# Will this change to a Trainium2 kernel pass its check?

The kernel runs 3 model parts in a row (unet, rnnt, qwen05) on the 8 cores of one Trainium2 chip. It is written with Tile and Bass and kept as a source tree under src/, which a build step joins into one file. The check builds it, runs it in the instruction-level simulator with the race detector on, and compares the outputs with a reference. The source before the change passes.

## The change

~~~diff
--- a/src/common/arena.py
+++ b/src/common/arena.py
@@ -12,7 +12,7 @@
     "qwen first": (15.25, 22.5),
     "rnnt weights": (27.5, 109),
     "unet gathers": (54, 62),
-    "unet convs": (62, 67),
+    "unet convs": (62, 68.5),
     "qwen weights 1": (27.5, 70.5),
     "qwen half 0": (70.75, 97.75),
     "qwen shared": (97.75, 109),
--- a/src/common/exchange.py
+++ b/src/common/exchange.py
@@ -1,20 +1,31 @@
 from contextlib import contextmanager
 GROUPS = [list(range(8))]
+RING = 8
 class Exchange:
     def __init__(self, k):
-        self.k, self.used = k, 0
+        self.k, self.used, self.sent = k, 0, []
     @contextmanager
-    def open(self, outs, sems):
-        with self.k.tc.collective(replica_groups=GROUPS, shared_outs=[t[:] for t in outs], sems=sems) as self.cc:
+    def open(self, outs, moves):
+        with self.k.tc.collective(replica_groups=GROUPS, shared_outs=[t[:] for t in outs], sems=RING + moves) as self.cc:
             yield
-        assert self.used == sems, self.used
+            for i in range(max(0, len(self.sent) - RING), len(self.sent)):
+                self.read(i)
+        assert self.used == moves, self.used
+    def read(self, i):
+        self.cc.wait_inc(self.cc.sems[i % RING], self.k.nc.gpsimd.remote_dma_broadcast_local_sem_inc, acquire_for_writing=[self.sent[i]], block_collective=True)
+    def send(self, dst, src, sem, pattern):
+        if len(self.sent) >= RING:
+            self.read(len(self.sent) - RING)
+        local = self.cc.sems[len(self.sent) % RING]
+        self.sent.append(src)
+        return self.cc.remote_dma_broadcast_einops(dst, src, remote_sem=sem, local_sem=local, **pattern)
     def gather(self, out, in_, pattern, hold=False):
         self.move([(out, in_)], hold, repeat=pattern)
     def scatter(self, out, in_, pattern):
         self.move([(out, in_)], rearrange=pattern)
     def move(self, moves, hold=False, **pattern):
-        sem = self.cc.sems[self.used]
+        sem = self.cc.sems[RING + self.used]
         self.used += 1
-        count = sum(self.cc.remote_dma_broadcast_einops(dst, src, remote_sem=sem, **pattern) for dst, src in moves)
+        count = sum(self.send(dst, src, sem, pattern) for dst, src in moves)
         self.cc.wait_inc(sem, count, acquire=[dst for dst, _ in moves], block_collective=hold)
 
--- a/src/common/groupnorm.py
+++ b/src/common/groupnorm.py
@@ -5,7 +5,7 @@
 def stats(k, s, parts, t):
     for i, part in enumerate(parts):
         s.dve.up(k.nc.vector.bn_stats(out=t.stats[:, i, :], in_=part))
-def run(k, s, parts, outs, t, gain, bias, func, bank, pending=None):
+def run(k, s, parts, h, outs, t, gain, bias, func, bank, pending=None):
     nc, v, w, dve = k.nc, k.nc.vector, t.w, s.dve
     def then(inst):
         dve.wait(dve, dve.up(inst))
@@ -31,5 +31,5 @@
     s.act.wait(dve, n)
     for part, out in zip(parts, outs):
         n = s.act.up(nc.scalar.activation(out=out, in_=part, func=func, scale=scale, bias=shift))
-    s.finished(s.act, n, t.h)
+    s.finished(s.act, n, h)
 
--- a/src/common/stream.py
+++ b/src/common/stream.py
@@ -1,5 +1,5 @@
 from typing import NamedTuple
-RING = 12
+RING = 4
 class Load(NamedTuple):
     tensor: object
     out: object
@@ -14,17 +14,18 @@
     def open(self, inst):
         inst.then_inc(self.gate, 1)
         self.opened += 1
-    def send(self, loads):
+    def send(self, groups):
         done, counts = {}, {}
         with self.tc.tile_critical(done=done):
             if self.opened:
                 self.queue.wait_ge(self.gate, self.opened)
-            for load in loads:
+            for group in groups:
                 sem = self.ring[self.turn % RING]
                 self.turn += 1
                 if counts.get(sem):
                     self.queue.wait_ge(sem, counts[sem])
-                self.queue.dma_start(out=load.out, in_=load.source).then_inc(sem, 16)
-                counts[sem] = counts.get(sem, 0) + 16
-                done.setdefault((sem, counts[sem]), []).append(load.tensor[:])
+                for load in group:
+                    self.queue.dma_start(out=load.out, in_=load.source).then_inc(sem, 16)
+                counts[sem] = counts.get(sem, 0) + 16 * len(group)
+                done[(sem, counts[sem])] = [t[:] for t in {load.tensor.name: load.tensor for load in group}.values()]
 
--- a/src/qwen05/load.py
+++ b/src/qwen05/load.py
@@ -8,15 +8,15 @@
     for j in range(2):
         loads.append(Load(w.q, w.q[:, :, j * 64 : j * 64 + 64], ins["w_q"][i].rearrange(TILES, p=128)[:, :, bass.ds(heads(k) * 64 + 448 * j, 64)]))
     loads += [whole(w.k, ins["w_k"][i].rearrange(TILES, p=128)), whole(w.v, ins["w_v"][i].rearrange(TILES, p=128))]
+    out = []
     for j in range(2):
-        loads.append(Load(w.o, w.o[64 * j : 64 * j + 64, :, :], ins["w_o"][i, 448 * j : 448 * j + 448, :].rearrange("(r d) c -> d r c", d=64)))
-    return loads
+        out.append(Load(w.o, w.o[64 * j : 64 * j + 64, :, :], ins["w_o"][i, 448 * j : 448 * j + 448, :].rearrange("(r d) c -> d r c", d=64)))
+    return [loads, out]
 def mlp(k, w, i):
     ins = k.group("qwen05_")
-    loads = [whole(t, ins[n][i].rearrange(TILES, p=128)) for t, n in ((w.gate, "w_gate"), (w.up, "w_up"))]
-    loads.append(Load(w.down, w.down[:, 0:4, :], ins["w_down"][i, 0:512, :].rearrange("(m p) c -> p m c", p=128)))
-    loads.append(Load(w.down, w.down[0:96, 4, :], ins["w_down"][i, 512:608, :]))
-    return loads
+    groups = [[whole(t, ins[n][i].rearrange(TILES, p=128))] for t, n in ((w.gate, "w_gate"), (w.up, "w_up"))]
+    first = Load(w.down, w.down[:, 0:4, :], ins["w_down"][i, 0:512, :].rearrange("(m p) c -> p m c", p=128))
+    return groups + [[first, Load(w.down, w.down[0:96, 4, :], ins["w_down"][i, 512:608, :])]]
 def vectors(k, p):
     ins, loads = k.group("qwen05_"), []
     for i in range(2):
@@ -26,5 +26,5 @@
         loads.append(Load(p.bv, p.bv[:, i, :], ins["b_v"][i].partition_broadcast(128)))
     for n, (name, i) in enumerate((("g_a", 0), ("g_m", 0), ("g_a", 1), ("g_m", 1))):
         loads.append(Load(p.gains, p.gains[:, n, :], ins[name][i].partition_broadcast(32)))
-    return loads + [whole(t, ins[n][:, :].rearrange("(i p) c -> p i c", p=128)) for t, n in zip(p.angles, ("cos", "sin"))]
+    return [loads + [whole(t, ins[n][:, :].rearrange("(i p) c -> p i c", p=128)) for t, n in zip(p.angles, ("cos", "sin"))]]
 
--- a/src/rnnt/load.py
+++ b/src/rnnt/load.py
@@ -11,10 +11,10 @@
     for i, n in enumerate(("b_o", "b_mdown")):
         loads.append(Load(p.bias, p.bias[:, i, :], ins[n][:].partition_broadcast(64)))
     loads += [whole(t, ins[n][:, :]) for t, n in zip(p.hc, ("h0", "c0"))]
-    return loads + matrix(p.w_in, ins["w_in"])
+    return [loads, matrix(p.w_in, ins["w_in"])]
 def second(k, p):
-    return matrix(p.w_back, k.group("rnnt_")["w_back"])
+    return [matrix(p.w_back, k.group("rnnt_")["w_back"])]
 def third(k, p):
     ins = k.group("rnnt_")
-    return [x for w, n in ((p.w_o, "w_o"), (p.w_up, "w_mup"), (p.w_down, "w_mdown")) for x in matrix(w, ins[n])]
+    return [matrix(w, ins[n]) for w, n in ((p.w_o, "w_o"), (p.w_up, "w_mup"), (p.w_down, "w_mdown"))]
 
--- a/src/unet/heads.py
+++ b/src/unet/heads.py
@@ -7,11 +7,11 @@
 def items(p):
     own = [item(p, p.q[:, t * 128 : t * 128 + 128], p.k, 0, p.mix[t][:]) for t in range(6)]
     rows = [slice(j * cf.HEAD, (j + 1) * cf.HEAD) for j in range(2)]
-    return own + [item(p, p.q2[x, :], p.k2[x, :], cf.HEAD * (j + 1), p.mix2[:, x]) for j, x in enumerate(rows)]
+    return own + [item(p, p.q2[x, :], p.k2[x, :], cf.HEAD * (j + 1), p.last[:, x]) for j, x in enumerate(rows)]
 def run(k, p):
     pairs = k.arena.pairs
     pe = [p.q, p.k, p.q2, p.k2, p.v, k.c.ident, *p.p, *p.pt, *pairs]
-    with order.section(k, pe=pe, act=[*pairs[:3], p.soft, *p.p, *p.pt], dve=[*pairs, p.soft, *p.pt, p.mix2]) as s:
+    with order.section(k, pe=pe, act=[*pairs[:3], p.soft, *p.p, *p.pt], dve=[*pairs, p.soft, *p.pt, p.last]) as s:
         counts = attend.run(k, s, items(p), p.p, p.pt, p.soft, None)
         for t in range(6):
             s.finished(s.dve, counts[t], p.mix[t])
--- a/src/unet/leave.py
+++ b/src/unet/leave.py
@@ -4,10 +4,10 @@
 from src.unet import config as cf
 def run(k, p):
     nc, banks, pairs = k.nc, k.arena.banks, k.arena.pairs
-    pe, n = [p.mixes, p.mix2, p.mixt, p.wo, p.y, k.c.ident, *pairs[:2]], cf.MINE
+    pe, n = [p.mixes, p.last, p.mixt, p.wo, p.y, k.c.ident, *pairs[:2]], cf.MINE
     with order.section(k, pe=pe, dve=[p.mixt, p.resid, p.y, p.yrows, *pairs[:2]]) as s:
         pairs_of_heads = [p.mixes[:, 2 * r : 2 * r + 2, :].rearrange("t r d -> t (r d)") for r in range(4)]
-        s.dve.wait(s.pe, s.pe.up(turn.blocks(k, banks(0), [*pairs_of_heads, p.mix2[:]], n)))
+        s.dve.wait(s.pe, s.pe.up(turn.blocks(k, banks(0), [*pairs_of_heads, p.last[:]], n)))
         s.pe.wait(s.dve, s.dve.up(nc.vector.tensor_copy(p.mixt[:].rearrange("p r t -> p (r t)"), turn.view(banks(0), 128, 5 * n))))
         for m in range(5):
             mm = matmul.accumulate(k, banks(2)[:, m * n : m * n + n], ((p.wo[:, r, m * 128 : m * 128 + 128], p.mixt[:, r, :]) for r in range(5)))
--- a/src/unet/load.py
+++ b/src/unet/load.py
@@ -4,12 +4,11 @@
 TILES = "(p k) c -> p k c"
 def first(k, p):
     ins = k.group("unet_")
-    loads = [whole(p.xs, ins["x"][:, :].rearrange("(n p) c -> p n c", n=6))]
-    for i, n in enumerate(cf.GAINS):
-        loads.append(Load(p.rows, p.rows[i : i + 1, :], ins[n][0:1, :] if n == "time" else ins[n][:].unsqueeze(0)))
-    return loads + [whole(p.w1, ins["w_c1"][:, :, :].rearrange("j (p k) c -> p j k c", k=cf.KT))]
+    rows = [Load(p.rows, p.rows[i : i + 1, :], ins[n][0:1, :] if n == "time" else ins[n][:].unsqueeze(0)) for i, n in enumerate(cf.GAINS)]
+    x = whole(p.xs, ins["x"][:, :].rearrange("(n p) c -> p n c", n=6))
+    return [[x], rows, [whole(p.w1, ins["w_c1"][:, :, :].rearrange("j (p k) c -> p j k c", k=cf.KT))]]
 def second(k, p):
-    return [whole(p.w2, k.group("unet_")["w_c2"][:, :, :].rearrange("j (p k) c -> p j k c", k=cf.KT))]
+    return [[whole(p.w2, k.group("unet_")["w_c2"][:, :, :].rearrange("j (p k) c -> p j k c", k=cf.KT))]]
 def third(k, p):
     ins = k.group("unet_")
     own, last = bass.ds(k.pid * cf.HEAD, cf.HEAD), slice(cf.LAST, cf.C)
@@ -18,8 +17,9 @@
     loads.append(Load(p.bv, p.bv[:, 0:64], ins["b_v"][own].partition_broadcast(128)))
     loads.append(Load(p.bv, p.bv[:, 64:192], ins["b_v"][last].partition_broadcast(128)))
     parts = ((p.wqk, 0, "w_q", own), (p.wqk, 64, "w_k", own), (p.wk2, 0, "w_k", last), (p.wq2, 0, "w_q", last), (p.wv, 0, "w_v", own), (p.wv, 64, "w_v", last))
+    weights = []
     for w, at, n, cols in parts:
         src = ins[n][:, :].rearrange(TILES, k=cf.KT)[:, :, cols]
-        loads.append(Load(w, w[:, :, at : at + src.shape[-1]], src))
-    return loads + [whole(p.wo, ins["w_o"][:, :].rearrange("(r p) c -> p r c", p=128))]
+        weights.append(Load(w, w[:, :, at : at + src.shape[-1]], src))
+    return [loads, weights, [whole(p.wo, ins["w_o"][:, :].rearrange("(r p) c -> p r c", p=128))]]
 
--- a/src/unet/norms.py
+++ b/src/unet/norms.py
@@ -12,7 +12,7 @@
     return [pair[0:80, b, 0 : cf.HALF] for b in range(2)]
 def send(k, p, n):
     for t, out in enumerate(p.every[n % 2]):
-        k.x.gather(out[:], p.h[t :: cf.KT, :], "R p t -> S (R p) t")
+        k.x.gather(out[:], p.h[n % 2][t :: cf.KT, :], "R p t -> S (R p) t")
     fill.run(k, k.arena.pairs[3], p.xs, cf.FILL[n])
 def open_section(k, p, source, turned=()):
     small = [*p.norm, k.arena.pairs[3], k.c.groups, k.c.centers]
@@ -24,14 +24,14 @@
         groupnorm.stats(k, s, halves(ps), p)
         s.dve.wait(s.dve, columns.to_columns(k, s, p.cols[:], p.rows[:], 7))
         s.dve.up(k.nc.vector.tensor_add(p.pend[:], p.col["b_c1c"], p.col["time"]))
-        groupnorm.run(k, s, halves(ps), halves(p.h), p, p.col["g_r1"], p.col["b_r1"], ACTF.Silu, 7)
+        groupnorm.run(k, s, halves(ps), p.h[0], halves(p.h[0]), p, p.col["g_r1"], p.col["b_r1"], ACTF.Silu, 7)
     send(k, p, 0)
     with order.section(k, dve=[pair, p.x]) as s:
         s.dve.up(k.nc.vector.tensor_copy(p.x[:], ps))
 def second(k, p, pair):
     with open_section(k, p, [pair, p.pend]) as s:
         groupnorm.stats(k, s, banks(pair), p)
-        groupnorm.run(k, s, banks(pair), halves(p.h), p, p.col["g_r2"], p.col["b_r2"], ACTF.Silu, 7, pending=p.pend[:])
+        groupnorm.run(k, s, banks(pair), p.h[1], halves(p.h[1]), p, p.col["g_r2"], p.col["b_r2"], ACTF.Silu, 7, pending=p.pend[:])
     send(k, p, 1)
 def third(k, p, pair):
     with open_section(k, p, [p.x, pair, p.res]) as s:
@@ -39,7 +39,7 @@
             s.dve.up(k.nc.vector.scalar_tensor_tensor(out=part, in0=conv, scalar=p.col["b_c2c"], in1=part, op0=ALU.add, op1=ALU.add))
         s.dve.own()
         groupnorm.stats(k, s, halves(p.x), p)
-        groupnorm.run(k, s, halves(p.x), halves(p.h), p, p.col["g_at"], p.col["b_at"], ACTF.Identity, 7)
+        groupnorm.run(k, s, halves(p.x), p.h[0], halves(p.h[0]), p, p.col["g_at"], p.col["b_at"], ACTF.Identity, 7)
         s.act.up(k.nc.scalar.activation(
             out=p.res[:].rearrange("c r (n s) -> c n r s", s=16), in_=p.x[:].rearrange("c (n r s) -> c n r s", n=6, s=16),
             func=ACTF.Identity, bias=p.col["b_o"], scale=1.0))
--- a/src/unet/plan.py
+++ b/src/unet/plan.py
@@ -9,6 +9,7 @@
         self.y, self.yrows = put("u_y", [128, 5, 96], BF16), put("u_yrows", [96, 640], BF16)
         put = k.arena.region("unet convs")
         self.w1, self.w2 = put("u_w1", [128, 3, 5, 80], BF16), put("u_w2", [128, 3, 5, 80], BF16)
+        second = put("u_h1", [80, 768], BF16)
         put = k.arena.region("unet work")
         self.xs = put("u_xs", [128, 6, 80], BF16)
         self.rows = put("u_rows", [len(cf.GAINS), 80], BF16)
@@ -17,7 +18,7 @@
         self.bq8, self.pend = put("u_bq8", [128, 2], F32), put("u_pend", [80, 1], F32)
         self.stats, self.w = put("u_stats", [80, 2, 6], F32), put("u_w", [80, 8], F32)
         self.x = put("u_x", [80, 768], F32)
-        self.h = put("u_h", [80, 768], BF16)
+        self.h = [put("u_h0", [80, 768], BF16), second]
         gathers = (put, k.arena.region("unet gathers"))
         self.every = [[place(f"u_every{n}{t}", [128, 768], BF16) for t in range(5)] for n, place in enumerate(gathers)]
         self.res = put("u_res", [80, 8, 96], F32)
@@ -27,7 +28,7 @@
         self.p = [put(f"u_p{i}", [128, 768], BF16) for i in range(2)]
         self.pt = [put(f"u_pt{i}", [128, 768], BF16) for i in range(2)]
         self.soft = put("u_soft", [128, 8, 4], F32)
-        self.mix, self.mix2 = [put(f"u_mix{t}", [128, 64], BF16) for t in range(6)], put("u_mix2", [96, 128], BF16)
+        self.mix, self.last = [put(f"u_mix{t}", [128, 64], BF16) for t in range(6)], put("u_last", [96, 128], BF16)
         self.mixes, self.mixt = put("u_mixes", [96, 8, 64], BF16), put("u_mixt", [128, 5, 96], BF16)
         self.resid = put("u_resid", [128, 5, 96], F32)
         self.slots = k.arena.region("unet slots")("u_slots", [96, 8, 640], BF16)
~~~

## Review

The change moves the unet convs boundary to 68.5, adds a ring of local semaphores to the exchange and groups the stream's loads. Which regions does src/common/arena.py declare, and how does it place tiles in them?

~~~text
$ cat -n src/common/arena.py | sed -n '1,70p'
1	from concourse import mybir
2	F32, BF16 = mybir.dt.float32, mybir.dt.bfloat16
3	BYTES = {F32: 4, BF16: 2}
4	BANK = 512
5	KB = 1024
6	SIZE = 207 * KB + 512
7	REGIONS = {
8	    "consts": (0, 1.75),
9	    "tables": (1.75, 12.5),
10	    "unet weights": (12.5, 27.5),
11	    "rnnt rows": (12.5, 15.25),
12	    "qwen first": (15.25, 22.5),
13	    "rnnt weights": (27.5, 109),
14	    "unet gathers": (54, 62),
15	    "unet convs": (62, 67),
16	    "qwen weights 1": (27.5, 70.5),
17	    "qwen half 0": (70.75, 97.75),
18	    "qwen shared": (97.75, 109),
19	    "qwen half 1": (109, 141.5),
20	    "unet work": (109, 145.5),
21	    "rnnt work": (109, 141.5),
22	    "rnnt vectors": (145.5, 151.5),
23	    "rnnt slots": (141.5, 151.75),
24	    "unet slots": (151.75, 161.75),
25	    "qwen weights 0": (162, 205),
26	    "angles": (205, 207.5),
27	    "qwen slots": (162, 190),
28	}
29	class Arena:
30	    def __init__(self, tc):
31	        self.nc = tc.nc
32	        self.slab = self.nc.alloc_sbuf_tensor("arena", [128, SIZE], mybir.dt.uint8)
33	        self.base = self.nc.sbuf_base - SIZE
34	        self.pairs = [self.nc.alloc_psum_tensor(f"banks{i}", [128, 2, BANK], F32) for i in range(4)]
35	    def banks(self, n):
36	        return self.pairs[n // 2][:, n % 2, :]
37	    def region(self, name):
38	        return Region(self, *(int(kb * KB) for kb in REGIONS[name]))
39	class Region:
40	    def __init__(self, arena, at, end):
41	        self.arena, self.at, self.end = arena, at, end
42	    def __call__(self, name, shape, dtype):
43	        size = BYTES[dtype]
44	        for n in shape[1:]:
45	            size *= n
46	        at, self.at = self.at, self.at + -(-size // 32) * 32
47	        assert at % 32 == 0 and self.at <= self.end, (name, self.at / KB, self.end / KB)
48	        return self.arena.nc.alloc_sbuf_tensor_at(name, list(shape), dtype, offset=self.arena.base + at)
~~~

The file lists the regions in kilobytes and bumps each tile by 32 byte steps: unet convs from 62 lies inside rnnt weights, 27.5 to 109, and qwen weights 1, 27.5 to 70.5, so the order of the loads decides the hazard. Which files does the source tree hold?

~~~text
$ wc -l src/*
    1 src/NAME
  206 src/build.py
   48 src/common/arena.py
   64 src/common/attend.py
    6 src/common/columns.py
   21 src/common/consts.py
   19 src/common/exchange.py
    8 src/common/fill.py
   34 src/common/groupnorm.py
   22 src/common/kernel.py
    7 src/common/matmul.py
   31 src/common/order.py
    3 src/common/roots.py
   29 src/common/stream.py
    9 src/common/turn.py
    6 src/main.py
   13 src/qwen05/columns.py
   12 src/qwen05/config.py
   12 src/qwen05/down.py
    2 src/qwen05/finish.py
   16 src/qwen05/fold.py
   24 src/qwen05/heads.py
   53 src/qwen05/layer.py
   29 src/qwen05/load.py
   17 src/qwen05/mixed.py
   43 src/qwen05/norm.py
   51 src/qwen05/plan.py
   28 src/qwen05/project.py
   37 src/qwen05/tables.py
   22 src/qwen05/up.py
   13 src/rnnt/config.py
   25 src/rnnt/down.py
   19 src/rnnt/drive.py
   11 src/rnnt/first.py
   21 src/rnnt/layer.py
   19 src/rnnt/load.py
   46 src/rnnt/lstm.py
   33 src/rnnt/plan.py
   24 src/rnnt/project.py
   28 src/rnnt/up.py
   51 src/schedule.py
   18 src/shards.py
   10 src/unet/config.py
   14 src/unet/conv.py
    6 src/unet/enter.py
   18 src/unet/heads.py
   23 src/unet/layer.py
   22 src/unet/leave.py
   24 src/unet/load.py
   48 src/unet/norms.py
   37 src/unet/plan.py
   50 src/unet/project.py
 1433 total
~~~

The listing shows src/schedule.py with 51 lines. Where does the schedule create the plans, open the exchange, and send each group of loads?

~~~text
$ cat -n src/schedule.py | sed -n '1,51p'
1	from src.common.kernel import Kernel
2	from src.qwen05 import layer as qwen_layer
3	from src.qwen05 import load as qwen_load
4	from src.qwen05 import plan as qwen_plan
5	from src.qwen05 import tables as qwen_tables
6	from src.rnnt import layer as rnnt_layer
7	from src.rnnt import load as rnnt_load
8	from src.rnnt import plan as rnnt_plan
9	from src.unet import layer as unet_layer
10	from src.unet import load as unet_load
11	from src.unet import plan as unet_plan
12	MOVES = 49
13	def run(tc, ins, outs):
14	    k = Kernel(tc, ins, outs)
15	    u, r, q = unet_plan.Plan(k), rnnt_plan.Plan(k), qwen_plan.Plan(k)
16	    w = [qwen_plan.Weights(k, i) for i in range(2)]
17	    send = k.stream.send
18	    def in_unet(stage):
19	        if stage == "conv1":
20	            send(unet_load.second(k, u))
21	            qwen_tables.fixed(k, q)
22	        elif stage == "conv2":
23	            send(unet_load.third(k, u) + qwen_load.vectors(k, q))
24	        elif stage == "heads":
25	            qwen_tables.loaded(k, q)
26	        elif stage == "project":
27	            send(rnnt_load.first(k, r) + rnnt_load.second(k, r))
28	    def in_qwen(i, stage):
29	        if i == 0 and stage == "columns":
30	            rnnt_layer.send(k, r)
31	        elif i == 0 and stage == "first":
32	            send(qwen_load.attention(k, w[1], 1))
33	            k.store(1, r.slots, range(4))
34	        elif i == 0 and stage == "second":
35	            send(qwen_load.mlp(k, w[1], 1)[:1])
36	        elif i == 0 and stage == "third":
37	            send(qwen_load.mlp(k, w[1], 1)[1:])
38	    with tc.manual_schedule(), k.x.open(u.shared + r.shared + q.shared, MOVES):
39	        send(unet_load.first(k, u))
40	        k.table("Silu")
41	        unet_layer.run(k, u, in_unet)
42	        send(rnnt_load.third(k, r))
43	        k.table("Sigmoid")
44	        rnnt_layer.steps(k, r, u.y, u.yrows)
45	        k.table("Exp")
46	        send(qwen_load.attention(k, w[0], 0))
47	        k.store(0, u.slots, range(6))
48	        rnnt_layer.mlp(k, r, q.halves, lambda: send(qwen_load.mlp(k, w[0], 0)))
49	        qwen_layer.run(k, q, w, r.sums, in_qwen)
50	        for h in q.halves:
51	            k.store(2, h.slots, h.tiles)
~~~

The schedule creates all plans first, sends unet first, second, third with vectors, then rnnt first and second, then rnnt third, with 49 moves in one collective. In which library file is the function remote_dma_broadcast_einops or the argument shared_outs defined?

~~~text
$ grep -rnE 'def remote_dma_broadcast_einops|shared_outs:|def collective\b|def tile_critical|class .*Collective' lib/concourse
(library or docs, not printed)
~~~

The grep pointed to tile.py line 603 for the collective's context, 952 for its broadcast method and 2266 for the opening method. Which sources does src send, and in which files?

~~~text
$ grep -rnE 'k\.x\.|\.(gather|scatter|move)\(|x\.open' src
src/qwen05/down.py:12:    k.x.scatter(h.parts[i][:], h.part[i][:], "R (S s) c -> S (R s) c")
src/qwen05/norm.py:34:        k.x.gather(out[:], h.h[16 * i : 16 * i + 16, :], "R s c -> S (R s) c")
src/qwen05/finish.py:2:    k.x.gather(h.slots[:], h.h[:], "R t c -> S t R c")
src/qwen05/heads.py:24:    k.x.move([(h.mixes[16 * t : 16 * t + 16, :, :], h.mix[t][:]) for t in (1, 0)], rearrange="R (S s) d -> S s R d")
src/schedule.py:38:    with tc.manual_schedule(), k.x.open(u.shared + r.shared + q.shared, MOVES):
src/common/exchange.py:12:        self.move([(out, in_)], hold, repeat=pattern)
src/common/exchange.py:14:        self.move([(out, in_)], rearrange=pattern)
src/rnnt/down.py:25:    k.x.gather(p.slots[:], p.yout[:], "R t c -> S t R c")
src/unet/leave.py:22:    k.x.gather(p.slots[:], p.yrows[:], "R t c -> S t R c", hold=True)
src/unet/heads.py:18:    k.x.move([(p.mixes[16 * t : 16 * t + 16, :, :], p.mix[t][:]) for t in range(6)], rearrange="R (S s) d -> S s R d")
src/unet/norms.py:15:        k.x.gather(out[:], p.h[t :: cf.KT, :], "R p t -> S (R p) t")
src/unet/norms.py:47:    k.x.scatter(p.resid_d[:, :], p.res[:], "R c S t -> S (R c) t")
~~~

The grep lists nine senders: src/unet/norms.py lines 15 and 47, src/unet/heads.py, src/unet/leave.py, src/rnnt/down.py and four in qwen05. Third rewrites h[0] after ten sends. What does the documentation of the class from line 603 of tile.py require of a kernel that names a local semaphore before it rewrites a send's source?

~~~text
$ cat -n lib/concourse/tile.py | sed -n '622,684p'
(library or docs, not printed)
~~~

The class documentation says Tile tracks nothing about such a send's completion, so writes traced ahead of its wait stand unguarded unless other signals order them. Sends 5 to 9 read h[1] under rnnt weights. In which order does src/unet/layer.py run the stages, and where does it open the stream's gate?

~~~text
$ cat -n src/unet/layer.py | sed -n '1,23p'
1	from src.unet import conv
2	from src.unet import enter
3	from src.unet import heads
4	from src.unet import leave
5	from src.unet import norms
6	from src.unet import project
7	def run(k, p, during):
8	    pairs = k.arena.pairs
9	    enter.run(k, p)
10	    norms.first(k, p)
11	    conv.run(k, p.w1, p.every[0], pairs[0])
12	    during("conv1")
13	    norms.second(k, p, pairs[0])
14	    conv.run(k, p.w2, p.every[1], pairs[1])
15	    during("conv2")
16	    norms.third(k, p, pairs[1])
17	    k.table("Exp")
18	    project.run(k, p)
19	    during("project")
20	    heads.run(k, p)
21	    during("heads")
22	    leave.run(k, p)
23	    leave.send(k, p)
~~~

The layer calls during(project) after third and project.run and ahead of heads, and no gate appears there. By then sends 0 to 15 stand traced (five, five, five and the scatter), so the ring's waits reach 7 and 8 and 9 stay open. Which rnnt tile covers u_h1's bytes?

~~~text
$ cat -n src/rnnt/plan.py | sed -n '1,33p'
1	from src.common.arena import BF16, F32
2	from src.rnnt.config import VECTORS
3	COUNT = sum(n for _, n in VECTORS)
4	class Plan:
5	    def __init__(self, k):
6	        put = k.arena.region("rnnt weights")
7	        self.w_in, self.w_back = put("r_win", [128, 5, 2560], BF16), put("r_wback", [128, 5, 2560], BF16)
8	        self.w_o = put("r_wo", [128, 5, 640], BF16)
9	        self.w_up, self.w_down = put("r_wup", [128, 5, 1280], BF16), put("r_wdown", [128, 10, 640], BF16)
10	        put = k.arena.region("rnnt vectors")
11	        self.rows, self.cols = put("r_rows", [COUNT, 128], BF16), put("r_cols", [128, COUNT], F32)
12	        self.bias = put("r_bias", [64, 2, 640], BF16)
13	        self.hc = [put("r_h0", [16, 640], BF16), put("r_c0", [16, 640], BF16)]
14	        put = k.arena.region("rnnt rows")
15	        self.yrows, self.yout = put("r_yrows", [64, 640], BF16), put("r_yout", [64, 640], BF16)
16	        put = k.arena.region("rnnt work")
17	        self.state0, self.cell = put("r_state0", [128, 80], BF16), put("r_cell", [128, 80], F32)
18	        self.drive = put("r_drive", [128, 4, 20, 16], F32)
19	        self.sig, self.sigo = put("r_sig", [128, 160], F32), put("r_sigo", [128, 80], F32)
20	        self.cand, self.out = put("r_cand", [128, 80], F32), put("r_out", [128, 80], F32)
21	        self.fc, self.ig = put("r_fc", [128, 80], F32), put("r_ig", [128, 80], F32)
22	        self.trail = put("r_trail", [128, 5, 64], BF16)
23	        self.xb, self.x1 = put("r_xb", [64, 2, 320], F32), put("r_x1", [64, 2, 320], F32)
24	        self.stats, self.mv, self.w = put("r_stats", [64, 2, 6], F32), put("r_mv", [64, 2], F32), put("r_w", [64, 4], F32)
25	        self.sums = put("r_sums", [64, 2], F32)
26	        self.hn, self.h = put("r_hn", [64, 640], BF16), put("r_h", [128, 5, 64], BF16)
27	        self.hid = put("r_hid", [128, 10, 64], BF16)
28	        self.slots = k.arena.region("rnnt slots")("r_slots", [64, 8, 640], BF16)
29	        self.shared = [self.slots]
30	        at, self.col = 0, {}
31	        for name, n in VECTORS:
32	            self.col[name] = self.cols[:, at : at + n]
33	            at += n
~~~

By rnnt/plan.py lines 6 and 7, r_wback follows r_win: 28160 plus 25600 gives 53760, and 79360 is its end, so its load covers u_h1 at 68288 to 69824. At the gate, its send waits for the counts opened before. Does src/unet/project.py, which the layer runs ahead of during(project), open the stream's gate, and had the matmul that opens it waited for the third gather's arrivals before it?

~~~text
$ cat -n src/unet/project.py | sed -n '1,50p'
1	from concourse import bass, mybir
2	from src.common import columns
3	from src.common import matmul
4	from src.common import order
5	from src.unet import config as cf
6	ALU, ACTF = mybir.AluOpType, mybir.ActivationFunctionType
7	TWO = "p (b c) -> p b c"
8	def own_positions(k, s, p, every):
9	    pid = k.nc.gpsimd.partition_id()
10	    for t in range(cf.KT):
11	        src = every[t][:].rearrange("p (n r s) -> p n r s", r=8, s=16)[:, :, bass.ds(pid, 1), :]
12	        s.pool.up(k.nc.gpsimd.tensor_copy(p.mine[:, t, :].rearrange("p (n r s) -> p n r s", r=1, s=16), src))
13	def run(k, p):
14	    nc, v, pairs, every = k.nc, k.nc.vector, k.arena.pairs, p.every[0]
15	    pe = [p.qrows, k.c.ident, p.wqk, p.wk2, p.wq2, p.wv, p.mine, *every, *pairs]
16	    act = [pairs[0], pairs[1], pairs[3], p.q, p.q2, p.k2, p.bq8, p.qcols]
17	    with order.section(k, pe=pe, act=act, dve=[pairs[0], *pairs[2:], p.k, p.v, p.qcols, p.bq8, p.bv], pool=[p.mine, *every]) as s:
18	        turned = columns.to_columns(k, s, p.qcols[:], p.qrows[:], 7)
19	        s.dve.wait(s.dve, turned)
20	        v.tensor_scalar_mul(p.bq8[0:64, 0:1], p.qcols[0:64, 0:1], 0.125)
21	        s.act.wait(s.dve, s.dve.up(v.tensor_scalar_mul(p.bq8[:, 1:2], p.qcols[:, 2:3], 0.125)))
22	        own_positions(k, s, p, every)
23	        for t in range(cf.KT):
24	            for w, pair in ((p.wqk, pairs[0]), (p.wk2, pairs[1])):
25	                for b in range(2):
26	                    mm = nc.tensor.matmul(pair[:, b, 0 : cf.HALF], lhsT=w[:, t, :], rhs=every[t][:, b * cf.HALF : (b + 1) * cf.HALF], start=t == 0, stop=t == cf.KT - 1)
27	                    if pair is pairs[0] and t == b == 0:
28	                        k.stream.open(mm)
29	                if t == cf.KT - 1:
30	                    s.pe.up(mm)
31	        own, both = s.pe.n - 1, s.pe.n
32	        s.act.wait(s.pe, own)
33	        s.act.up(nc.scalar.activation(out=p.q[:].rearrange(TWO, b=2), in_=pairs[0][0:64, :, 0 : cf.HALF], func=ACTF.Identity, scale=0.125, bias=p.bq8[0:64, 0:1]))
34	        s.dve.wait(s.pe, own)
35	        s.dve.up(v.tensor_scalar(out=p.k[:].rearrange(TWO, b=2), in0=pairs[0][64:128, :, 0 : cf.HALF], scalar1=p.qcols[64:128, 0:1], scalar2=None, op0=ALU.add))
36	        s.act.wait(s.pe, both)
37	        s.act.up(nc.scalar.activation(out=p.k2[:].rearrange(TWO, b=2), in_=pairs[1][:, :, 0 : cf.HALF], func=ACTF.Identity, scale=1.0, bias=p.qcols[:, 1:2]))
38	        for b in range(3):
39	            ps = k.arena.banks(4 + b)
40	            for r in range(2):
41	                at = (2 * b + r) * 128
42	                mm = matmul.accumulate(k, ps[:, r * 192 : r * 192 + 192], ((every[t][:, at : at + 128], p.wv[:, t, :]) for t in range(cf.KT)))
43	            s.dve.wait(s.pe, s.pe.up(mm))
44	            s.dve.up(v.tensor_tensor(
45	                out=p.v[:, 2 * b : 2 * b + 2, :], in0=ps[:, 0 : cf.HALF].rearrange("p (r c) -> p r c", r=2), in1=p.bv[:].unsqueeze(1).broadcast_to([128, 2, 192]), op=ALU.add))
46	        ps = k.arena.banks(7)[:, 0 : cf.MINE]
47	        s.pe.wait(s.pool, s.pool.n)
48	        s.pe.wait(s.dve, turned)
49	        s.act.wait(s.pe, s.pe.up(matmul.accumulate(k, ps, ((p.wq2[:, t, :], p.mine[:, t, :]) for t in range(cf.KT)))))
50	        s.act.up(nc.scalar.activation(out=p.q2[:], in_=ps, func=ACTF.Identity, scale=0.125, bias=p.bq8[:, 1:2]))
~~~

project.py line 15 lists the tiles of every[0] for PE, and line 28 opens the gate from the first matmul of the loop at line 23, so the third gather likely precedes r_wback. Still open are res (send 15) and mix (sends 16 to 21), whose waits come eight sends later. At which offsets do they lie in unet work?

~~~text
$ cat -n src/unet/plan.py | sed -n '1,37p'
1	from src.common.arena import BF16, F32
2	from src.unet import config as cf
3	class Plan:
4	    def __init__(self, k):
5	        put = k.arena.region("unet weights")
6	        self.wqk, self.wk2, self.wq2 = (put(f"u_w{n}", [128, 5, 128], BF16) for n in ("qk", "k2", "q2"))
7	        self.wv, self.bv = put("u_wv", [128, 5, 192], BF16), put("u_bv", [128, 192], BF16)
8	        self.wo = put("u_wo", [128, 5, 640], BF16)
9	        self.y, self.yrows = put("u_y", [128, 5, 96], BF16), put("u_yrows", [96, 640], BF16)
10	        put = k.arena.region("unet convs")
11	        self.w1, self.w2 = put("u_w1", [128, 3, 5, 80], BF16), put("u_w2", [128, 3, 5, 80], BF16)
12	        put = k.arena.region("unet work")
13	        self.xs = put("u_xs", [128, 6, 80], BF16)
14	        self.rows = put("u_rows", [len(cf.GAINS), 80], BF16)
15	        self.qrows = put("u_qrows", [3, 128], BF16)
16	        self.cols, self.qcols = put("u_cols", [80, 10], F32), put("u_qcols", [128, 3], F32)
17	        self.bq8, self.pend = put("u_bq8", [128, 2], F32), put("u_pend", [80, 1], F32)
18	        self.stats, self.w = put("u_stats", [80, 2, 6], F32), put("u_w", [80, 8], F32)
19	        self.x = put("u_x", [80, 768], F32)
20	        self.h = put("u_h", [80, 768], BF16)
21	        gathers = (put, k.arena.region("unet gathers"))
22	        self.every = [[place(f"u_every{n}{t}", [128, 768], BF16) for t in range(5)] for n, place in enumerate(gathers)]
23	        self.res = put("u_res", [80, 8, 96], F32)
24	        self.mine = put("u_mine", [128, 5, 96], BF16)
25	        self.q, self.k = put("u_q", [64, 768], BF16), put("u_k", [64, 768], BF16)
26	        self.q2, self.k2, self.v = put("u_q2", [128, 96], BF16), put("u_k2", [128, 768], BF16), put("u_v", [128, 6, 192], BF16)
27	        self.p = [put(f"u_p{i}", [128, 768], BF16) for i in range(2)]
28	        self.pt = [put(f"u_pt{i}", [128, 768], BF16) for i in range(2)]
29	        self.soft = put("u_soft", [128, 8, 4], F32)
30	        self.mix, self.mix2 = [put(f"u_mix{t}", [128, 64], BF16) for t in range(6)], put("u_mix2", [96, 128], BF16)
31	        self.mixes, self.mixt = put("u_mixes", [96, 8, 64], BF16), put("u_mixt", [128, 5, 96], BF16)
32	        self.resid = put("u_resid", [128, 5, 96], F32)
33	        self.slots = k.arena.region("unet slots")("u_slots", [96, 8, 640], BF16)
34	        self.resid_d = k.nc.dram_tensor("u_resid_d", [640, 96], F32)
35	        self.col = {n: self.cols[:, i : i + 1] for i, n in enumerate(cf.GAINS)}
36	        self.norm = [self.stats, self.w, self.cols]
37	        self.shared = [*self.every[0], *self.every[1], self.resid_d, self.mixes, self.slots]
~~~

Summing the shapes of unet/plan.py with 32 byte steps, u_res starts at 13920 in the work region and ends at 16992, while r_hn, r_h and r_hid span 13760 to 16960 of rnnt work, which also starts at 109. The rnnt work is traced after send 22 and before send 23, whose ring wait is for send 15. Does src/unet/leave.py, which ends ahead of rnnt, let DVE, ACT or PE wait for anything that proves the peers received send 15, such as the held gather?

~~~text
$ cat -n src/unet/leave.py | sed -n '1,22p'
1	from src.common import matmul
2	from src.common import order
3	from src.common import turn
4	from src.unet import config as cf
5	def run(k, p):
6	    nc, banks, pairs = k.nc, k.arena.banks, k.arena.pairs
7	    pe, n = [p.mixes, p.mix2, p.mixt, p.wo, p.y, k.c.ident, *pairs[:2]], cf.MINE
8	    with order.section(k, pe=pe, dve=[p.mixt, p.resid, p.y, p.yrows, *pairs[:2]]) as s:
9	        pairs_of_heads = [p.mixes[:, 2 * r : 2 * r + 2, :].rearrange("t r d -> t (r d)") for r in range(4)]
10	        s.dve.wait(s.pe, s.pe.up(turn.blocks(k, banks(0), [*pairs_of_heads, p.mix2[:]], n)))
11	        s.pe.wait(s.dve, s.dve.up(nc.vector.tensor_copy(p.mixt[:].rearrange("p r t -> p (r t)"), turn.view(banks(0), 128, 5 * n))))
12	        for m in range(5):
13	            mm = matmul.accumulate(k, banks(2)[:, m * n : m * n + n], ((p.wo[:, r, m * 128 : m * 128 + 128], p.mixt[:, r, :]) for r in range(5)))
14	        s.dve.wait(s.pe, s.pe.up(mm))
15	        flat = "p m t -> p (m t)"
16	        done = s.dve.up(nc.vector.tensor_add(p.y[:].rearrange(flat), banks(2)[:, 0 : 5 * n], p.resid[:].rearrange(flat)))
17	        s.finished(s.dve, done, p.y)
18	        s.pe.wait(s.dve, done)
19	        s.dve.wait(s.pe, s.pe.up(turn.blocks(k, banks(1), [p.y[:, m, :] for m in range(5)], 128)))
20	        s.dve.up(nc.vector.tensor_copy(p.yrows[:], turn.view(banks(1), n, cf.C)))
21	def send(k, p):
22	    k.x.gather(p.slots[:], p.yrows[:], "R t c -> S t R c", hold=True)
~~~

leave.py line 22 holds Pool until the peers' yrows arrive. Which engine writes r_hn in src/rnnt/project.py, and what does its section wait for?

~~~text
$ cat -n src/rnnt/project.py | sed -n '1,24p'
1	from concourse import mybir
2	from src.common import matmul
3	from src.common import order
4	from src.common import roots
5	from src.rnnt import config as cf
6	ALU = mybir.AluOpType
7	def run(k, p):
8	    nc, v, pair = k.nc, k.nc.vector, k.arena.pairs[0]
9	    work = [p.stats, p.mv, p.w, p.x1]
10	    with order.section(k, pe=[p.w_o, p.trail, pair], dve=[pair, p.xb, *work], pool=[p.w, p.x1, p.xb, p.bias, k.c.neg_half]) as s:
11	        outs = [pair[0 : cf.ROWS, b, 0 : cf.HALF] for b in range(2)]
12	        done = [s.pe.up(mm) for mm in matmul.wide(k, outs, p.w_o, p.trail, cf.KT, cf.HALF)]
13	        for b in range(2):
14	            s.dve.wait(s.pe, done[b])
15	            s.dve.wait(s.dve, s.dve.up(v.tensor_add(p.x1[:, b, :], outs[b], p.xb[:, b, :])))
16	            s.dve.up(v.bn_stats(out=p.stats[:, b, :], in_=p.x1[:, b, :]))
17	        s.dve.own()
18	        s.dve.wait(s.dve, s.dve.up(v.bn_aggr(out=p.mv[:], in_=p.stats[:])))
19	        s.pool.wait(s.dve, s.dve.up(v.tensor_scalar(out=p.w[:, 0:1], in0=p.mv[:, 1:2], scalar1=cf.EPS, scalar2=None, op0=ALU.add)))
20	        s.dve.wait(s.pool, roots.inverse(k, s, p.w[:, 1:2], p.w[:, 0:1]))
21	        n = s.dve.up(v.tensor_scalar(
22	            out=p.hn[:], in0=p.x1[:].rearrange("t b c -> t (b c)"), scalar1=p.mv[:, 0:1], scalar2=p.w[:, 1:2], op0=ALU.subtract, op1=ALU.mult))
23	        s.finished(s.dve, n, p.hn)
24	        s.pool.up(nc.gpsimd.tensor_tensor(out=p.xb[:], in0=p.x1[:], in1=p.bias[:, 1, :].rearrange("t (b c) -> t b c", b=2), op=ALU.add))
~~~

project.py lines 20 to 22 write r_hn after Pool's root, so u_res is likely covered. Two points stay open, the reuse of a stream semaphore across sends and the qwen05 sources. Does the changed kernel pass the check?

## Verdict

1. The change gives each send a slot of eight local semaphores, waits for it eight sends later, adds u_h1 and groups the loads on four semaphores. Before, Tile tracked each send's end; tile.py lines 632 to 653 say it now does not.
2. Memory: u_h1 spans 68288 to 69824, inside unet convs' end of 70144. r_wback spans 53760 to 79360, and its load follows sends 0 to 15, so waits 8 and 9 come later. Project.py line 28 opens the gate from a matmul whose section lists every[0]; peers' third gather follows their use of sends 5 to 9. order.py was not read.
3. h[0] is rewritten after second arrivals, which likewise imply that peers received sends 0 to 4.
4. The weightiest risk: u_res (13920 to 16992, send 15) lies under r_hn (13760 to 15040), r_h and r_hid, written before send 23. leave.py line 22 holds Pool until the peers' rows arrive, which follow their residual; project.py lines 20 to 22 make r_hn wait for Pool. The same order likely covers mix.
5. Slots: Pool's wait ahead of reuse, last eight waits at close. Semaphores of the exchange's slots and the stream's ring and gate: 49 + 12 + 1 before, 57 + 4 + 1 now.
6. Open: the qwen05 sources and a pending load (u_wo) sharing a stream semaphore with r_wback. Weighed as likely safe.

Forecast: passes.

## The check

~~~text
tile_stack_unet_rnnt_qwen05.py: 50 modules, 1291 lines
Relative error of output 0 in the simulator: 2.676e-03
Relative error of output 1 in the simulator: 3.648e-03
Relative error of output 2 in the simulator: 4.122e-03
1 passed
~~~

## What the pass rests on

The run passed with relative errors of 2.676e-03 to 4.122e-03, which does not show why. Of the choices read, the two buffers for h stand between an unfinished send and the next norm's write. Does the changed kernel still pass if both norms share u_h0?

The second buffer u_h1 keeps the second norm's activation from writing the source of sends 0 to 4. Their local waits are traced with sends 8 to 12, after that activation, and the arrivals of the first gather show that the peers' sends reached this core, not that its own reached the peers. With u_h0 used for both norms, nothing read so far orders the Activation write behind the sends' reads, so the race detector should report a RaceCondition on u_h0.

~~~diff
--- a/src/unet/plan.py
+++ b/src/unet/plan.py
@@ -18,7 +18,7 @@
         self.bq8, self.pend = put("u_bq8", [128, 2], F32), put("u_pend", [80, 1], F32)
         self.stats, self.w = put("u_stats", [80, 2, 6], F32), put("u_w", [80, 8], F32)
         self.x = put("u_x", [80, 768], F32)
-        self.h = [put("u_h0", [80, 768], BF16), second]
+        self.h = [put("u_h0", [80, 768], BF16)] * 2
         gathers = (put, k.arena.region("unet gathers"))
         self.every = [[place(f"u_every{n}{t}", [128, 768], BF16) for t in range(5)] for n, place in enumerate(gathers)]
         self.res = put("u_res", [80, 8, 96], F32)
~~~

The build likely succeeds, and the simulator stops with a data race (RaceCondition) on u_h0 between the second norm's Activation write and a read by one of the first gather's sends.

~~~text
tile_stack_unet_rnnt_qwen05.py: 50 modules, 1291 lines
E   concourse.bass_interp.WorkerRaceCondition: Worker process crashed during simulation: 1 (exit code 1), 2 (exit code 1), 3 (exit code 1), 4 (exit code 1), 5 (exit code 1), 6 (exit code 1), 7 (exit code 1), 8 (exit code 1)
E   Worker 1 raised bass_rust.RaceCondition: Single-core race (core 0)
E   WRITE(timed_kernel/u_h0_130) without proper synchronization with prior op READ(timed_kernel/u_h0_130) that updates collective_0_88 to 16, but this WRITE only waited on collective_0_88 >= 0. The prior op reads the source of core 0's remote-DMA group 1: 8 of 8 directions arrived; core 0 semaphore 118: arrival value 2, this WRITE is ordered after 16; core 4 semaphore 118: arrival value 8, this WRITE is ordered after 0; core 6 semaphore 118: arrival value 10, this WRITE is ordered after 0; core 3 semaphore 118: arrival value 10, this WRITE is ordered after 0; core 1 semaphore 118: arrival value 8, this WRITE is ordered after 0; core 2 semaphore 118: arrival value 8, this WRITE is ordered after 0; core 5 semaphore 118: arrival value 8, this WRITE is ordered after 0; core 7 semaphore 118: arrival value 8, this WRITE is ordered after 0 (semaphore values counted in increments since the start of the program).
E   Prior Instruction I-353 :  PL RemoteDMABroadcastHostgenTriggerAnt wait:S[monotonic_255]>=R[Pool_monotonic_255_cnt] out=[dt.bfloat16@timed_kernel/u_every00_131_set:[[768, 128], [1, 768]]] in=[dt.bfloat16@timed_kernel/u_h0_130_set:[[3840, 16], [1, 768]]] contiguous_bytes=1536 remote_sem=118 remote_sem_name=collective_8_88 local_sem_update=SyncUpdate(sync_type='semaphore', id=110, ant_name='collective_0_88', update_mode='sem-add-imm', update_value=16, update_reg=None) src_stride_d=0 src_stride_i=1310720 src_stride_j=0 dst_stride_s=4194304 dst_stride_i=262144 dst_stride_j=0 dim_i=16 dim_j=1 dst_shared=False cce=0 cce_dtype=0 replica_group_size=8 port_peer_only=False  layer=timed_kernel
E   Current Instruction I-486 : ACT Activation wait:S[Pool_88]>=8 out=[dt.bfloat16@timed_kernel/u_h0_130_set:[[768, 80], [1, 384]]] in=[dt.float32@banks0_set:[[1024, 80], [1, 384]], dt.float32@timed_kernel/u_w_128_set+4:[[8, 80], [1, 1]], dt.float32@timed_kernel/u_w_128_set+3:[[8, 80], [1, 1]], 0] func=ActivationFunctionType.Silu  update:S[act]++1 layer=timed_kernel
E   Prior READ AP: PhysicalAccessPattern(ap=[[3840, 16], [1, 768]], offset=0, dtype=dt.bfloat16, dynamic_ap_info=None, memref='timed_kernel/u_h0_130', memsetref='timed_kernel/u_h0_130_set', shape_register=None, bass_ap=None)
E   Current WRITE AP: PhysicalAccessPattern(ap=[[768, 80], [1, 384]], offset=0, dtype=dt.bfloat16, dynamic_ap_info=None, memref='timed_kernel/u_h0_130', memsetref='timed_kernel/u_h0_130_set', shape_register=None, bass_ap=None)
E   Shadow view of prior READ:63
E   Shadow view of current WRITE:61
E   Prior Instruction Traceback:
E     File "test_sim_stack_unet_rnnt_qwen05.py", line 1161, in test_tile_stack_unet_rnnt_qwen05
E       _rtest()
E     File "test_sim_stack_unet_rnnt_qwen05.py", line 867, in test_tile_stack_unet_rnnt_qwen05
E       _ret = tile_stack_unet_rnnt_qwen05_kernel(tc, ins, outs)
E     File "src/main.py:6, in tile_stack_unet_rnnt_qwen05_kernel
E       schedule__run(tc, ins, outs)
E     File "src/schedule.py:41, in schedule__run
E       unet_layer__run(k, u, in_unet)
E     File "src/unet/layer.py:10, in unet_layer__run
E       unet_norms__first(k, p)
E     File "src/unet/norms.py:28, in unet_norms__first
E       unet_norms__send(k, p, 0)
E     File "src/unet/norms.py:15, in unet_norms__send
E       k.x.gather(out[:], p.h[n % 2][t :: unet_config__KT, :], "R p t -> S (R p) t")
E     File "src/common/exchange.py:23, in gather
E       self.move([(out, in_)], hold, repeat=pattern)
E     File "src/common/exchange.py:29, in move
E       count = sum(self.send(dst, src, sem, pattern) for dst, src in moves)
E     File "src/common/exchange.py:29, in <genexpr>
E       count = sum(self.send(dst, src, sem, pattern) for dst, src in moves)
E     File "src/common/exchange.py:21, in send
E       return self.cc.remote_dma_broadcast_einops(dst, src, remote_sem=sem, local_sem=local, **pattern)
E     File "concourse/tile.py", line 989, in remote_dma_broadcast_einops
E     File "concourse/bass.py", line 830, in remote_dma_broadcast_einops
E   Current Instruction Traceback:
E     File "test_sim_stack_unet_rnnt_qwen05.py", line 1161, in test_tile_stack_unet_rnnt_qwen05
E       _rtest()
E     File "test_sim_stack_unet_rnnt_qwen05.py", line 867, in test_tile_stack_unet_rnnt_qwen05
...
E     File "src/common/groupnorm.py:33, in common_groupnorm__run
E       n = s.act.up(nc.scalar.activation(out=out, in_=part, func=func, scale=scale, bias=shift))
E   caused by RuntimeError: in instruction I-486: OpDebugInfo(OpDebugInfoData { op_name: None, tensorizer_id: None, filename: Some("tile_stack_unet_rnnt_qwen05.py"), lineno: Some(1024), bass_funcname: Some("common_groupnorm__run"), kernel_name: Some("test_tile_stack_unet_rnnt_qwen05:timed_kernel"), 
E   (The other workers' errors are in this exception's `raised`, and on stderr.)
1 failed
~~~

## Why

The passing change gives the second norm its own source, u_h1, in src/unet/plan.py, so its Activation does not write u_h0 while sends 0 to 4 may still be reading it. Exchange.send waits for send 0 at send 8, traced after that Activation. With both norms on u_h0, the run failed with a RaceCondition: the Activation's write had waited for collective_0_88 >= 0, where the send's read raises it to 16. The runs do not isolate what protects u_h0 at the third norm, u_h1 under r_wback, or u_res under r_hn. To carry away: one buffer for the first two norms held in the source before the change, whose sends named no local semaphore; with local semaphores waited for eight sends later, one buffer failed and two held.

Read before the verdict: src/common/arena.py:1-70, src/schedule.py:1-51, lib/concourse/tile.py:622-684, src/unet/layer.py:1-23, src/rnnt/plan.py:1-33, src/unet/project.py:1-50, src/unet/plan.py:1-37, src/unet/leave.py:1-22, src/rnnt/project.py:1-24.
